# Will this change to a Trainium2 kernel pass its check?

The kernel runs 3 model parts in a row (wan, longf, mobilellm) on the 8 cores of one Trainium2 chip. It is written with Tile and Bass and kept as a source tree under src/, which a build step joins into one file. The check builds it, runs it in the instruction-level simulator with the race detector on, and compares the outputs with a reference. The source before the change passes.

## The change

~~~diff
--- a/src/common/columns.py
+++ b/src/common/columns.py
@@ -1,34 +1,35 @@
 import concourse.bass as bass
+from src.common import loads
 from src.common.arena import Buf
 from src.common.kit import BF16, F32
 def buffers(name, first, turned, last):
     return [Buf(f"{name}.rows", 256, first, turned), Buf(f"{name}.cols", 512, turned, last)]
 def begin(kit, name, vectors, engine):
-    rows, at = kit.sb(f"{name}.rows", [128, 128], BF16), 0
+    rows, at, moves = kit.sb(f"{name}.rows", [128, 128], BF16), 0, []
     if any(kit.ins[source].shape[0] % 128 for _, source, _ in vectors):
         kit.nc.vector.memset(rows[:], 0.0)
     for _, source, n in vectors:
         vector, full = kit.ins[source], kit.ins[source].shape[0] // 128
-        engine.dma_start(out=rows[at:at + full, :], in_=vector[:128 * full].rearrange("(t p) -> t p", p=128))
+        moves.append((rows[at:at + full, :], vector[:128 * full].rearrange("(t p) -> t p", p=128)))
         if full < n:
-            engine.dma_start(out=rows[at + full:at + n, :vector.shape[0] - 128 * full], in_=vector[128 * full:].unsqueeze(0))
+            moves.append((rows[at + full:at + n, :vector.shape[0] - 128 * full], vector[128 * full:].unsqueeze(0)))
         at += n
+    loads.start(kit, engine, f"{name}.rows", rows, moves)
     kit.live[f"{name}.vectors"] = vectors
 def turn(kit, name):
-    nc, vectors, rows = kit.nc, kit.live[f"{name}.vectors"], kit.live[f"{name}.rows"]
-    cols, at = kit.sb(f"{name}.cols", [128, 128], F32), 0
+    vectors, at = kit.live[f"{name}.vectors"], 0
+    cols = kit.sb(f"{name}.cols", [128, 128], F32)
     for key, _, n in vectors:
         kit.col[key] = cols[:, at:at + n]
         at += n
-    ps = kit.ps("tr", [128, 128], BF16)
-    nc.tensor.transpose(ps[:, :at], rows[:at, :], kit.const["ident"][:at, :at])
-    nc.vector.tensor_copy(out=cols[:, :at], in_=ps[:, :at])
+    turn_rows(kit, kit.live[f"{name}.rows"], cols, at)
+def turn_rows(kit, rows, cols, count):
+    ps = kit.ps("tr", [128, count], BF16)
+    kit.nc.tensor.transpose(ps[:], rows[:count, :], kit.const["ident"][:count, :count])
+    kit.nc.vector.tensor_copy(out=cols[:, :count], in_=ps[:])
 def begin_pair(kit, name, sources, pairs, engine):
     rows, at = kit.sb(f"{name}_rows", [128, 128], BF16), bass.ds(kit.pid(engine) % pairs * 128, 128)
-    for i, source in enumerate(sources):
-        engine.dma_start(out=rows[i:i + 1, :], in_=kit.ins[source][at].unsqueeze(0))
+    loads.start(kit, engine, name, rows, [(rows[i:i + 1, :], kit.ins[s][at].unsqueeze(0)) for i, s in enumerate(sources)])
 def turn_pair(kit, name, count):
-    cols, ps = kit.sb(name, [128, count], F32), kit.ps("tr", [128, count], BF16)
-    kit.nc.tensor.transpose(ps[:], kit.live[f"{name}_rows"][:count, :], kit.const["ident"][:count, :count])
-    kit.nc.vector.tensor_copy(out=cols[:], in_=ps[:])
+    turn_rows(kit, kit.live[f"{name}_rows"], kit.sb(name, [128, count], F32), count)
 
--- /dev/null
+++ b/src/common/loads.py
@@ -0,0 +1,6 @@
+def start(kit, engine, name, tile, moves):
+    sem = kit.tc.alloc_semaphore(f"load_{name}".replace(".", "_"))
+    with kit.tc.tile_critical(name=f"load_{name}", done={(sem, 16 * len(moves)): [tile]}):
+        for out, source in moves:
+            engine.dma_start(out=out, in_=source).then_inc(sem, 16)
+
--- a/src/schedule.py
+++ b/src/schedule.py
@@ -31,7 +31,7 @@
 from src.mobilellm import qkv as mobile_qkv
 RING_BYTES, LANES = 8 * 12288, 4
 LIMIT = 200 * 1024
-STAGES = ["begin", "wan.mod", "wan.norm", "wan.qkv", "wan.ckv", "wan.attend", "wan.mix", "wan.out", "wan.cross", "wan.cout",
+STAGES = ["begin", "wan.mod", "wan.norm", "wan.qkv", "wan.attend", "wan.mix", "wan.out", "wan.cross", "wan.cout",
           "wan.ffn", "longf.qkv", "wan.emit", "longf.attend", "longf.out", "longf.ffn", "mobilellm.norm", "mobilellm.qkv",
           "longf.emit", "mobilellm.attend", "mobilellm.out", "mobilellm.ffn", "mobilellm.emit", "end"]
 def _open(tc, ins, outs):
@@ -83,9 +83,7 @@
     wan_norm_in.run(kit)
     _begin_later(kit)
     wan_qkv.run(kit)
-    wan_cross_kv.run(kit)
-    wan_mod.rest(kit)
-    wan_attend.run(kit)
+    wan_attend.run(kit, wan_cross_kv.steps(kit) + wan_mod.rest(kit))
     kit.tc.no_sync_barrier()
     wan_mod.rest_arrived(kit)
     wan_mix.own_rows(kit)
--- a/src/wan/attend.py
+++ b/src/wan/attend.py
@@ -1,40 +1,9 @@
 from src.common import softmax
-from src.common.kit import ACT, ALU, BF16, F32
+from src.common.kit import ACT, BF16
 from src.common.matmul import chain
-from src.common.norms import inverse_root
-from src.common.pipeline import by_hand, skewed
+from src.common.pipeline import skewed
 from src.wan import config as c
-def _roots(kit):
-    nc, ssqs = kit.nc, kit.live["wan.ssqs"]
-    total = kit.sb("wan.ssq_sum", [128, 3, 8], F32)
-    both, gap = total[:, 0:2], total[:, 2]
-    nc.vector.tensor_tensor(out=both, in0=ssqs[:, 0:2], in1=ssqs[:, 2:4], op=ALU.add)
-    for g in (4, 6):
-        nc.vector.tensor_tensor(out=both, in0=both, in1=ssqs[:, g:g + 2], op=ALU.add)
-    nc.vector.tensor_tensor(out=gap, in0=total[:, 1], in1=total[:, 0], op=ALU.subtract)
-    r, half = kit.sb("wan.rstds", [128, 3, 4], F32), kit.live["wan.half"][:, 0:1]
-    for i, col in ((0, 4), (2, 0)):
-        cols = slice(col, col + 4)
-        nc.vector.scalar_tensor_tensor(out=r[:, i], in0=gap[:, cols], scalar=half, in1=total[:, 0, cols], op0=ALU.mult, op1=ALU.add)
-    nc.vector.tensor_scalar(out=gap, in0=gap, scalar1=half, scalar2=-1.0, op0=ALU.mult, op1=ALU.mult)
-    nc.vector.tensor_tensor(out=r[:, 1], in0=gap[:, 4:8], in1=total[:, 1, 4:8], op=ALU.add)
-    inverse_root(kit, r[:], r[:], c.D, c.EPS)
-    nc.vector.tensor_single_scalar(out=r[:, 2], in_=r[:, 2], scalar=c.SCALE, op=ALU.mult)
-    return r
-def _scale_keys(kit, r):
-    nc, rows = kit.nc, []
-    with by_hand(kit):
-        for half in range(2):
-            rows.append(kit.ps("mix", [128, c.HALF]))
-            for t in range(c.HALF_TILES):
-                diag = kit.sb("wan.diag", [128, 128], F32, t)
-                nc.vector.tensor_scalar_mul(out=diag[:], in0=kit.const["ident32"][:], scalar1=r[:, half, t:t + 1])
-                nc.tensor.matmul(rows[half][:, 128 * t:128 * t + 128], lhsT=kit.const["ones32"][:], rhs=diag[:],
-                                 start=True, stop=True)
-        for ps, name in zip(rows, ("wan.kT", "wan.kT_far")):
-            kT = kit.live[name]
-            for j in range(c.HEADS_HERE):
-                nc.vector.tensor_tensor(out=kT[:, j], in0=kT[:, j], in1=ps[:], op=ALU.mult)
+from src.wan.qkv import query_scale
 class _Attention:
     def __init__(self, kit, r):
         self.kit, self.r, self.row, self.s, self.p, self.ps, self.pT = kit, r, {}, {}, {}, {}, {}
@@ -47,7 +16,7 @@
             kit.nc.tensor.matmul(s[:, c.HALF * half:c.HALF * half + c.HALF], lhsT=q, rhs=self.kT[half][:, j, :],
                                  start=True, stop=True)
         self.p[u] = kit.sb("wan.p", [128, c.ROWS], BF16, u)
-        self.row[u] = softmax.Rows(kit, "wan", s[:], self.p[u][:], 128, self.r[:, 2, t:t + 1], u)
+        self.row[u] = softmax.Rows(kit, "wan", s[:], self.p[u][:], 128, self.r[:, t:t + 1], u)
     def weights(self, u):
         self.row[u].shift()
         self.row[u].exponentials()
@@ -61,14 +30,17 @@
         softmax.evacuate(self.kit, u, self.pT[j][:, :, 128 * t:128 * t + 128], self.ps[u][:], 2)
     def mix(self, u):
         j, t = divmod(u, 4)
-        if t < 3:
+        parts = {3: slice(0, c.HALF)} if j < 2 else {2: slice(0, 384), 3: slice(384, c.HALF)}
+        if t not in parts:
             return
-        kit, ps = self.kit, self.kit.ps("mix", [128, c.HALF])
-        chain(kit.nc, ps[:], [(self.v[i // 4][:, i % 4, 128 * j:128 * j + 128], self.pT[j][:, i, :]) for i in range(8)])
-        kit.nc.scalar.activation(out=self.mixed[:, j, :], in_=ps[:], func=ACT.Identity, bias=kit.col["wan.b_v"][:, j:j + 1])
-def run(kit):
-    r = _roots(kit)
-    _scale_keys(kit, r)
-    a = _Attention(kit, r)
-    skewed(kit, 12, [(0, a.scores), (1, a.weights), (2, a.normalize), (3, a.evacuate), (4, a.mix)])
+        kit, at, n = self.kit, parts[t], parts[t].stop - parts[t].start
+        ps = kit.ps("mix", [128, n])
+        chain(kit.nc, ps[:], [(self.v[i // 4][:, i % 4, 128 * j:128 * j + 128], self.pT[j][:, i, at]) for i in range(8)])
+        kit.nc.scalar.activation(out=self.mixed[:, j, at], in_=ps[:], func=ACT.Identity, bias=kit.col["wan.b_v"][:, j:j + 1])
+def run(kit, gaps):
+    a = _Attention(kit, query_scale(kit))
+    def fill(u):
+        if u < len(gaps):
+            gaps[u]()
+    skewed(kit, 12, [(0, a.scores), (0, fill), (1, a.weights), (2, a.normalize), (3, a.evacuate), (4, a.mix)])
 
--- a/src/wan/cross_kv.py
+++ b/src/wan/cross_kv.py
@@ -1,3 +1,4 @@
+from src.common import loads
 from src.common.kit import ACT, ALU, BF16, F32
 from src.common.matmul import chain
 from src.common.norms import inverse_root
@@ -5,38 +6,48 @@
 from src.wan import config as c
 def begin(kit):
     mem = kit.sb("wan.mem", [128, c.D], BF16)
-    kit.nc.gpsimd.dma_start(out=mem[:], in_=kit.ins["wan_mem"])
-def run(kit):
-    nc, H = kit.nc, c.HEADS_HERE
-    mem, memT = kit.live["wan.mem"], kit.sb("wan.memT", [128, c.KT, 128], BF16)
-    for g in range(3):
-        ps = kit.ps("tr", [128, 4, 128], BF16)
+    loads.start(kit, kit.nc.gpsimd, "wan.mem", mem, [(mem[:], kit.ins["wan_mem"])])
+class _Own:
+    def __init__(self, kit):
+        self.kit, self.w, self.sq = kit, None, {}
+        self.memT = kit.sb("wan.memT", [128, c.KT, 128], BF16)
+        self.k, self.v = kit.sb("wan.ck_own", [128, c.HEADS_HERE, 128], BF16), kit.sb("wan.cv_own", [128, 384], BF16)
+        self.gain = kit.sb("wan.ck_gain", [128, c.HEADS_HERE], F32)
+    def turn(self, g):
+        kit, mem, ps = self.kit, self.kit.live["wan.mem"], self.kit.ps("gap", [128, 4, 128], BF16)
         for i in range(4):
             t = 4 * g + i
-            nc.tensor.transpose(ps[:, i, :], mem[:, 128 * t:128 * t + 128], kit.const["ident"][:])
-        nc.vector.tensor_copy(out=memT[:, 4 * g:4 * g + 4, :], in_=ps[:])
-    gain = kit.sb("wan.ck_gain", [128, H], F32)
-    nc.vector.tensor_tensor(out=gain[:], in0=kit.col["wan.g_ckn"], in1=kit.col["wan.g_cqn"], op=ALU.mult)
-    own, bias = kit.sb("wan.ck_own", [128, H, 128], BF16), kit.col["wan.b_ck"]
-    w, total = kit.stream.take("wan.ck"), kit.ps("st", [128, 128])
-    for j in range(H):
-        ps = kit.ps("mm", [128, 128])
-        chain(nc, ps[:], [(w[:, t, 128 * j:128 * j + 128], memT[:, t, :]) for t in range(c.KT)])
-        nc.vector.tensor_scalar(out=own[:, j, :], in0=ps[:], scalar1=bias[:, j:j + 1], scalar2=gain[:, j:j + 1],
+            kit.nc.tensor.transpose(ps[:, i, :], mem[:, 128 * t:128 * t + 128], kit.const["ident"][:])
+        kit.nc.vector.tensor_copy(out=self.memT[:, 4 * g:4 * g + 4, :], in_=ps[:])
+    def key(self, j):
+        kit, nc, bias = self.kit, self.kit.nc, self.kit.col["wan.b_ck"]
+        if j == 0:
+            self.w = kit.stream.take("wan.ck")
+            nc.gpsimd.tensor_tensor(out=self.gain[:], in0=kit.col["wan.g_ckn"], in1=kit.col["wan.g_cqn"], op=ALU.mult)
+        ps = kit.ps("gap", [128, 128])
+        chain(nc, ps[:], [(self.w[:, t, 128 * j:128 * j + 128], self.memT[:, t, :]) for t in range(c.KT)])
+        nc.vector.tensor_scalar(out=self.k[:, j, :], in0=ps[:], scalar1=bias[:, j:j + 1], scalar2=self.gain[:, j:j + 1],
                                 op0=ALU.add, op1=ALU.mult)
-        sq = kit.sb("wan.ck_sq", [128, 128], BF16, j)
-        nc.scalar.activation(out=sq[:], in_=ps[:], func=ACT.Square, bias=bias[:, j:j + 1])
-        nc.tensor.matmul(total[:], lhsT=kit.const["ones"][:], rhs=sq[:], start=j == 0, stop=j == H - 1)
-    ssq = kit.sb("wan.ck_ssq", [128, 128], F32)
-    nc.vector.tensor_copy(out=ssq[:], in_=total[:])
-    w, ps = kit.stream.take("wan.cv"), kit.ps("mm", [128, 384])
-    chain(nc, ps[:], [(memT[:, t, :], w[:, t, :]) for t in range(c.KT)])
-    own_v = kit.sb("wan.cv_own", [128, 384], BF16)
-    nc.vector.tensor_copy(out=own_v[:], in_=ps[:])
-    ck, cv, ssqs = kit.live["wan.ck"], kit.live["wan.cv"], kit.live["wan.ck_ssqs"]
-    kit.cross.gather("wan.ckv", [
-        (ck[:].rearrange("p r j c -> p r (j c)"), own[:].rearrange("p j c -> p (j c)")), (cv[:], own_v[:]),
-        (ssqs[:].rearrange("p g h c -> p (g h) c"), ssq[:])])
+        self.sq[j] = kit.sb("wan.ck_sq", [128, 128], BF16, j)
+        nc.scalar.activation(out=self.sq[j][:], in_=ps[:], func=ACT.Square, bias=bias[:, j:j + 1])
+    def value(self):
+        kit, nc = self.kit, self.kit.nc
+        w, ps = kit.stream.take("wan.cv"), kit.ps("gap", [128, 384])
+        chain(nc, ps[:], [(self.memT[:, t, :], w[:, t, :]) for t in range(c.KT)])
+        nc.vector.tensor_copy(out=self.v[:], in_=ps[:])
+    def send(self):
+        kit, nc, total = self.kit, self.kit.nc, self.kit.ps("gap", [128, 128])
+        chain(nc, total[:], [(kit.const["ones"][:], self.sq[j][:]) for j in range(c.HEADS_HERE)])
+        ssq = kit.sb("wan.ck_ssq", [128, 128], F32)
+        nc.vector.tensor_copy(out=ssq[:], in_=total[:])
+        ck, cv, ssqs = kit.live["wan.ck"], kit.live["wan.cv"], kit.live["wan.ck_ssqs"]
+        kit.cross.gather("wan.ckv", [
+            (ck[:].rearrange("p r j c -> p r (j c)"), self.k[:].rearrange("p j c -> p (j c)")), (cv[:], self.v[:]),
+            (ssqs[:].rearrange("p g h c -> p (g h) c"), ssq[:])])
+def steps(kit):
+    own = _Own(kit)
+    return [lambda: own.turn(0), lambda: own.turn(1), lambda: own.turn(2), lambda: own.key(0), lambda: own.key(1),
+            lambda: own.key(2), own.value, own.send]
 def scale(kit):
     nc, H, ck, ssqs = kit.nc, c.HEADS_HERE, kit.live["wan.ck"], kit.live["wan.ck_ssqs"]
     rstd = kit.sb("wan.ck_rstd", [128, 2, 128], F32)
--- a/src/wan/mod.py
+++ b/src/wan/mod.py
@@ -1,16 +1,15 @@
+from src.common import loads
 from src.common.kit import ACT, ALU, BF16, F32
 from src.common.matmul import chain
 from src.wan import config as c
 TILES = 6 * c.KT
 def begin(kit):
-    nc = kit.nc
-    cond = kit.sb("wan.cond", [c.KT, 128], BF16)
-    nc.scalar.dma_start(out=cond[:], in_=kit.ins["wan_cond"][0].rearrange("(t p) -> t p", p=128))
-    bias = kit.sb("wan.mod_bias_rows", [128, 128], BF16)
-    nc.scalar.dma_start(out=bias[:TILES, :], in_=kit.ins["wan_b_mod"].rearrange("(t p) -> t p", p=128))
-def _part(kit, key, turn, out):
+    for name, source, n in (("wan.cond", kit.ins["wan_cond"][0], c.KT), ("wan.mod_bias_rows", kit.ins["wan_b_mod"], TILES)):
+        rows = kit.sb(name, [n, 128], BF16)
+        loads.start(kit, kit.nc.scalar, name, rows, [(rows[:], source.rearrange("(t p) -> t p", p=128))])
+def _part(kit, key, turn, out, group):
     nc, cond = kit.nc, kit.live["wan.condT"]
-    w, ps, own = kit.stream.take(f"wan.{key}"), kit.ps("st", [128, 3]), kit.sb("wan.mod_own", [128, 3], F32, turn)
+    w, ps, own = kit.stream.take(f"wan.{key}"), kit.ps(group, [128, 3]), kit.sb("wan.mod_own", [128, 3], F32, turn)
     for j in range(3):
         chain(nc, ps[:, j:j + 1], [(w[:, t, 128 * j:128 * j + 128], cond[:, t:t + 1]) for t in range(c.KT)])
     nc.vector.tensor_copy(out=own[:], in_=ps[:])
@@ -28,13 +27,17 @@
         at = bias[:, 12 * i:12 * i + 12]
         nc.vector.tensor_single_scalar(out=at, in_=at, scalar=1.0, op=ALU.add)
     all_ = kit.live["wan.mod_in"]
-    kit.cross.gather("wan.mod_in", [_part(kit, "mod_in", 0, all_[:])])
+    kit.cross.gather("wan.mod_in", [_part(kit, "mod_in", 0, all_[:], "st")])
     flat = all_[:].rearrange("p r f -> p (r f)")
     nc.vector.tensor_tensor(out=flat, in0=flat, in1=bias[:, :24], op=ALU.add)
     kit.col |= {"wan.shift1": flat[:, 0:12], "wan.gain1": flat[:, 12:24]}
 def rest(kit):
-    all_ = kit.live["wan.mod_rest"]
-    kit.cross.gather("wan.mod_rest", [_part(kit, f"mod_rest{i}", i + 1, all_[:, i]) for i in range(2)])
+    all_, pairs = kit.live["wan.mod_rest"], []
+    def step(i):
+        pairs.append(_part(kit, f"mod_rest{i}", i + 1, all_[:, i], "gap"))
+        if i == 1:
+            kit.cross.gather("wan.mod_rest", pairs)
+    return [lambda: step(0), lambda: step(1)]
 def rest_arrived(kit):
     flat = kit.live["wan.mod_rest"][:].rearrange("p a r f -> p (a r f)")
     kit.nc.vector.tensor_tensor(out=flat, in0=flat, in1=kit.live["wan.mod_bias"][:, 24:], op=ALU.add)
--- a/src/wan/norm_in.py
+++ b/src/wan/norm_in.py
@@ -1,4 +1,5 @@
 import concourse.bass as bass
+from src.common import loads
 from src.common.kit import ALU, BF16, F32
 from src.common.norms import affine, inverse_root
 from src.wan import config as c
@@ -8,11 +9,11 @@
     for t in range(c.HALF_TILES):
         x = kit.sb("wan.xrow", [128, c.D], BF16, t)
         kit.live[f"wan.xrow{t}"] = x
-        nc.sync.dma_start(out=x[:], in_=kit.ins["wan_x"][bass.ds(half * c.HALF + 128 * t, 128), :])
+        loads.start(kit, nc.sync, f"wan.x{t}", x, [(x[:], kit.ins["wan_x"][bass.ds(half * c.HALF + 128 * t, 128), :])])
     for i, name in enumerate(("cos", "sin")):
         rows = kit.sb("wan.trig_rows", [128, c.HALF_TILES, 64], BF16, i)
         kit.live[f"wan.{name}_rows"] = rows
-        nc.gpsimd.dma_start(out=rows[:], in_=kit.ins[f"wan_{name}"].rearrange("(t p) e -> p t e", p=128))
+        loads.start(kit, nc.gpsimd, f"wan.{name}", rows, [(rows[:], kit.ins[f"wan_{name}"].rearrange("(t p) e -> p t e", p=128))])
 def run(kit):
     nc, ident = kit.nc, kit.const["ident"]
     for i, name in enumerate(("cos", "sin")):
--- a/src/wan/plan.py
+++ b/src/wan/plan.py
@@ -6,13 +6,13 @@
 COLUMNS = [("b_q", 3), ("b_k", 3), ("g_qn", 3), ("g_kn", 3), ("b_v", 3), ("b_ck", 3), ("g_ckn", 3),
            ("g_cqn", 3), ("b_o", 12), ("b_cq", 12), ("b_co", 12), ("b_cv", 12), ("b_up", 18), ("b_down", 12)]
 BANKS = {"mm": (0, 1, 2), "tr": (3, 4), "st": (5,), "xt": (0, 1, 2, 3, 4, 5), "sc": (0, 1, 2, 3),
-         "tp": (4, 5), "mix": (6, 7), "acc": (2, 3, 4, 5, 6, 7), "up": (0, 1)}
+         "tp": (4, 5), "mix": (6,), "gap": (7,), "acc": (2, 3, 4, 5, 6, 7), "up": (0, 1)}
 def chunks():
     widths = [min(128, c.FF_HERE - at) for at in range(0, c.FF_HERE, 128)]
     return [widths[i:i + c.FF_CHUNK] for i in range(0, len(widths), c.FF_CHUNK)]
 def loads():
     out = [my_columns("wan.mod_in", "wan_w_mod", c.KT, 0, 384)]
-    out += [rows(f"wan.{n}", f"wan_w_{n}", 0, c.KT, 0, 384) for n in ("q", "k", "v", "ck", "cv")]
+    out += [rows(f"wan.{n}", f"wan_w_{n}", 0, c.KT, 0, 384) for n in ("k", "q", "v", "ck", "cv")]
     out += [my_columns(f"wan.mod_rest{i}", "wan_w_mod", c.KT, 3072 * (i + 1), 384) for i in range(2)]
     out += [rows(f"wan.{n}{i}", f"wan_w_{n}", 0, c.KT, 512 * i, 512) for n in ("o", "cq", "co") for i in range(3)]
     for i, widths in enumerate(chunks()):
@@ -23,9 +23,9 @@
 INBOX = [("wan.mod_in", [128, 8, 3], F32, "begin", "wan.norm"), ("wan.mod_rest", [128, 2, 8, 3], F32, "begin", "wan.emit"),
          ("wan.ck", [128, 8, 3, 128], BF16, "begin", "wan.cross"),
          ("wan.cv", [128, 8, 384], BF16, "begin", "wan.cross"), ("wan.ck_ssqs", [128, 4, 2, 128], F32, "begin", "wan.out"),
-         ("wan.ssqs", [128, 8, 8], F32, "begin", "wan.attend"), ("wan.kT_far", [128, 3, 512], BF16, "begin", "wan.attend"),
+         ("wan.ssqs_k", [128, 8, 4], F32, "begin", "wan.qkv"), ("wan.ssqs_q", [128, 8, 4], F32, "begin", "wan.attend"), ("wan.kT_far", [128, 3, 512], BF16, "begin", "wan.attend"),
          ("wan.v_far", [128, 4, 384], BF16, "begin", "wan.attend"), ("wan.mixes", [128, 8, 3, 64], BF16, "begin", "wan.out")]
-EXCHANGES = ["wan.mod_in", "wan.mod_rest", "wan.ckv", "wan.ssq", "wan.swap_k", "wan.swap_v", "wan.mix"]
+EXCHANGES = ["wan.mod_in", "wan.mod_rest", "wan.ckv", "wan.ssq_k", "wan.ssq_q", "wan.swap_k", "wan.swap_v", "wan.mix"]
 STAGE = [("wan.stage", [8, c.OWN, c.D])]
 INBOX_2 = [(f"wan.{n}_far", [128, c.KT, c.OWN], BF16, "wan.out", "wan.ffn") for n in ("h", "ff")]
 def buffers():
@@ -35,10 +35,10 @@
         Buf("wan.cond", 256, "begin", "wan.mod"), Buf("wan.condT", 32, "wan.mod", "wan.attend"),
         Buf("wan.mod_own", 12, "wan.mod", "wan.attend", 3),
         Buf("wan.mod_bias_rows", 256, "begin", "wan.mod"), Buf("wan.mod_bias", 288, "wan.mod", "wan.out"),
-        Buf("wan.mem", 3072, "wan.norm", "wan.ckv"), Buf("wan.memT", tile, "wan.ckv", "wan.ckv"),
-        Buf("wan.ck_own", 768, "wan.ckv", "wan.mix"), Buf("wan.cv_own", 768, "wan.ckv", "wan.mix"),
-        Buf("wan.ck_sq", 256, "wan.ckv", "wan.ckv", 3), Buf("wan.ck_ssq", 512, "wan.ckv", "wan.mix"),
-        Buf("wan.ck_gain", 12, "wan.ckv", "wan.ckv"),
+        Buf("wan.mem", 3072, "wan.norm", "wan.attend"), Buf("wan.memT", tile, "wan.attend", "wan.attend"),
+        Buf("wan.ck_own", 768, "wan.attend", "wan.mix"), Buf("wan.cv_own", 768, "wan.attend", "wan.mix"),
+        Buf("wan.ck_sq", 256, "wan.attend", "wan.attend", 3), Buf("wan.ck_ssq", 512, "wan.attend", "wan.mix"),
+        Buf("wan.ck_gain", 12, "wan.attend", "wan.attend"),
         Buf("wan.ck_rstd", 1024, "wan.mix", "wan.cross"),
         Buf("wan.xrow", 3072, "begin", "wan.norm", 4), Buf("wan.xhat", 3072, "wan.norm", "wan.norm", 2),
         Buf("wan.bn", 96, "wan.norm", "wan.norm", 4), Buf("wan.hT", 4 * tile, "wan.norm", "wan.qkv"),
@@ -47,9 +47,10 @@
         Buf("wan.pre", 1024, "wan.qkv", "wan.qkv", 3), Buf("wan.sq", 1024, "wan.qkv", "wan.qkv", 3),
         Buf("wan.rope.a", 2048, "wan.qkv", "wan.qkv", 2), Buf("wan.rope.b", 2048, "wan.qkv", "wan.qkv", 2),
         Buf("wan.qT", 3072, "wan.qkv", "wan.attend"), Buf("wan.kT", 3072, "wan.qkv", "wan.attend"),
-        Buf("wan.v", 3072, "wan.qkv", "wan.attend"), Buf("wan.ssq", 32, "wan.qkv", "wan.attend"), Buf("wan.half", 4, "begin", "wan.attend"),
-        Buf("wan.ssq_sum", 96, "wan.attend", "wan.attend"),
-        Buf("wan.rstds", 48, "wan.attend", "wan.attend"), Buf("wan.diag", 512, "wan.attend", "wan.attend", 2),
+        Buf("wan.v", 3072, "wan.qkv", "wan.attend"), Buf("wan.ssq_k", 16, "wan.qkv", "wan.attend"), Buf("wan.ssq_q", 16, "wan.qkv", "wan.attend"),
+        Buf("wan.half", 4, "begin", "wan.attend"),
+        Buf("wan.ssq_sum", 48, "wan.qkv", "wan.attend", 2),
+        Buf("wan.rstd_k", 16, "wan.qkv", "wan.qkv"), Buf("wan.rstd_q", 16, "wan.attend", "wan.attend"), Buf("wan.diag", 512, "wan.qkv", "wan.qkv", 2),
         Buf("wan.small", 16, "wan.attend", "wan.attend", 4), Buf("wan.p", 2048, "wan.attend", "wan.attend", 3),
         Buf("wan.pT", 8192, "wan.attend", "wan.attend", 2), Buf("wan.mix", 3072, "wan.attend", "wan.mix"),
         Buf("wan.xown", 3072, "wan.norm", "wan.mix"), Buf("wan.bias_o", 48, "wan.mix", "wan.out"),
--- a/src/wan/qkv.py
+++ b/src/wan/qkv.py
@@ -1,11 +1,12 @@
 from src.common import rope
 from src.common.kit import ACT, ALU, BF16, F32
 from src.common.matmul import chain
+from src.common.norms import inverse_root
 from src.common.pipeline import by_hand, skewed
 from src.wan import config as c
 class _Turned:
-    def __init__(self, kit, which, out, total, column):
-        self.kit, self.out, self.total, self.column = kit, out, total, column
+    def __init__(self, kit, which, out):
+        self.kit, self.which, self.out, self.total = kit, which, out, kit.ps("st", [128, c.HALF_TILES])
         self.w = kit.stream.take(f"wan.{which}")
         self.bias, self.gain = kit.col[f"wan.b_{which}"], kit.col[f"wan.g_{which}n"]
         self.ps, self.pre, self.sq, self.quarter = {}, {}, {}, {}
@@ -24,34 +25,59 @@
         self.quarter[j] = rope.turn(kit, "tr", self.pre[j][:], [128, c.HALF],
                                     kit.const["turn_pairs"][:].rearrange("p a b -> p (a b)"))
         for t in range(c.HALF_TILES):
-            at = self.column + t
-            kit.nc.tensor.matmul(self.total[:, at:at + 1], lhsT=self.sq[j][:, 128 * t:128 * t + 128],
-                                 rhs=kit.const["ones"][:, 0:1], start=j == 0 and at == 0,
+            kit.nc.tensor.matmul(self.total[:, t:t + 1], lhsT=self.sq[j][:, 128 * t:128 * t + 128],
+                                 rhs=kit.const["ones"][:, 0:1], start=j == 0 and t == 0,
                                  stop=j == c.HEADS_HERE - 1, skip_group_check=True)
     def combine(self, j):
         live = self.kit.live
         rope.combine(self.kit, "wan.rope", [(slice(0, 128), self.out[:, j, :])], self.pre[j][:], self.quarter[j][:], [128, c.HALF],
                      live["wan.cos"][:], live["wan.sin"][:], j)
-    def stages(self):
-        return [(0, self.product), (0, self.evacuate), (1, self.turn), (1, self.combine)]
+    def run(self):
+        kit = self.kit
+        skewed(kit, c.HEADS_HERE, [(0, self.product), (0, self.evacuate), (1, self.turn), (1, self.combine)])
+        ssq = kit.sb(f"wan.ssq_{self.which}", [128, c.HALF_TILES], F32)
+        kit.nc.vector.tensor_copy(out=ssq[:], in_=self.total[:])
+        kit.cross.gather(f"wan.ssq_{self.which}", [(kit.live[f"wan.ssqs_{self.which}"][:], ssq[:])])
 def _flat(tile):
     return tile[:].rearrange("p a b -> p (a b)")
+def _root(kit, which):
+    nc, ssqs = kit.nc, kit.live[f"wan.ssqs_{which}"]
+    total, r = kit.sb("wan.ssq_sum", [128, 3, 4], F32), kit.sb(f"wan.rstd_{which}", [128, 4], F32)
+    both, gap = total[:, 0:2], total[:, 2]
+    nc.vector.tensor_tensor(out=both, in0=ssqs[:, 0:2], in1=ssqs[:, 2:4], op=ALU.add)
+    for g in (4, 6):
+        nc.vector.tensor_tensor(out=both, in0=both, in1=ssqs[:, g:g + 2], op=ALU.add)
+    nc.vector.tensor_tensor(out=gap, in0=total[:, 1], in1=total[:, 0], op=ALU.subtract)
+    nc.vector.scalar_tensor_tensor(out=r[:], in0=gap, scalar=kit.live["wan.half"][:, 0:1], in1=total[:, 0],
+                                   op0=ALU.mult, op1=ALU.add)
+    inverse_root(kit, r[:], r[:], c.D, c.EPS)
+    return r
+def _scale_keys(kit, kT):
+    nc, r, ps = kit.nc, _root(kit, "k"), kit.ps("mm", [128, c.HALF])
+    for t in range(c.HALF_TILES):
+        diag = kit.sb("wan.diag", [128, 128], F32, t)
+        nc.vector.tensor_scalar_mul(out=diag[:], in0=kit.const["ident32"][:], scalar1=r[:, t:t + 1])
+        nc.tensor.matmul(ps[:, 128 * t:128 * t + 128], lhsT=kit.const["ones32"][:], rhs=diag[:], start=True, stop=True)
+    for j in range(c.HEADS_HERE):
+        nc.vector.tensor_tensor(out=kT[:, j], in0=kT[:, j], in1=ps[:], op=ALU.mult)
+def query_scale(kit):
+    r = _root(kit, "q")
+    kit.nc.vector.tensor_single_scalar(out=r[:], in_=r[:], scalar=c.SCALE, op=ALU.mult)
+    return r
 def run(kit):
     nc, live = kit.nc, kit.live
     qT, kT = kit.sb("wan.qT", [128, 3, c.HALF], BF16), kit.sb("wan.kT", [128, 3, c.HALF], BF16)
     v, hT = kit.sb("wan.v", [128, 4, 384], BF16), live["wan.hT"]
-    total = kit.ps("st", [128, 8])
-    skewed(kit, c.HEADS_HERE, _Turned(kit, "q", qT, total, 0).stages())
-    skewed(kit, c.HEADS_HERE, _Turned(kit, "k", kT, total, 4).stages())
-    ssq = kit.sb("wan.ssq", [128, 8], F32)
-    nc.vector.tensor_copy(out=ssq[:], in_=total[:])
-    kit.cross.gather("wan.ssq", [(live["wan.ssqs"][:], ssq[:])])
-    kit.cross.swap("wan.swap_k", [(_flat(live["wan.kT_far"]), _flat(kT))])
+    _Turned(kit, "k", kT).run()
+    _Turned(kit, "q", qT).run()
     w = kit.stream.take("wan.v")
     with by_hand(kit):
         for t in range(c.HALF_TILES):
             ps = kit.ps("mm", [128, 384])
             chain(nc, ps[:], [(hT[:, f, 128 * t:128 * t + 128], w[:, f, :]) for f in range(c.KT)])
             nc.scalar.copy(out=v[:, t, :], in_=ps[:])
+            if t == 0:
+                _scale_keys(kit, kT)
+    kit.cross.swap("wan.swap_k", [(_flat(live["wan.kT_far"]), _flat(kT))])
     kit.cross.swap("wan.swap_v", [(_flat(live["wan.v_far"]), _flat(v))])
 
~~~

## Review

The change moves begin loads into tile_critical with semaphores, splits the ssq exchange, and interleaves cross K/V and modulation steps into attention. In which order does src/schedule.py open buffers, start loads and call the Wan stages?

~~~text
$ cat -n src/schedule.py | sed -n '30,109p'
30	from src.mobilellm import plan as mobile_plan
31	from src.mobilellm import qkv as mobile_qkv
32	RING_BYTES, LANES = 8 * 12288, 4
33	LIMIT = 200 * 1024
34	STAGES = ["begin", "wan.mod", "wan.norm", "wan.qkv", "wan.ckv", "wan.attend", "wan.mix", "wan.out", "wan.cross", "wan.cout",
35	          "wan.ffn", "longf.qkv", "wan.emit", "longf.attend", "longf.out", "longf.ffn", "mobilellm.norm", "mobilellm.qkv",
36	          "longf.emit", "mobilellm.attend", "mobilellm.out", "mobilellm.ffn", "mobilellm.emit", "end"]
37	def _open(tc, ins, outs):
38	    kit = Kit(tc, tc.nc, {name: t[:] for name, t in ins.items()}, outs)
39	    bufs = [*consts.buffers(), *wan_plan.buffers(), *longf_plan.buffers(), *mobile_plan.buffers(), 
40	            *exchange.buffers(wan_plan.INBOX + wan_plan.INBOX_2 + longf_plan.INBOX + mobile_plan.INBOX)]
41	    bufs += columns.buffers("later", "wan.norm", "wan.out", "mobilellm.ffn")
42	    banks = wan_plan.BANKS | longf_plan.BANKS | mobile_plan.BANKS
43	    kit.arena = Arena(tc, STAGES, bufs, banks, RING_BYTES, LIMIT)
44	    kit.stream = Stream(kit, [*wan_plan.loads(), *longf_plan.loads(), *mobile_plan.loads()], RING_BYTES, LANES)
45	    kit.cross = Exchange(kit)
46	    kit.cross.open(wan_plan.INBOX, [], wan_plan.EXCHANGES)
47	    return kit
48	def _begin(kit):
49	    nc = kit.nc
50	    for engine in (nc.sync, nc.gpsimd):
51	        kit.pid(engine)
52	    wan_mod.begin(kit)
53	    columns.begin(kit, "wan", [(f"wan.{n}", f"wan_{n}", t) for n, t in wan_plan.COLUMNS], nc.scalar)
54	    kit.stream.run_ahead("wan.mod_in")
55	    wan_norm_in.begin(kit)
56	    kit.stream.run_ahead()
57	    consts.make(kit)
58	    positions.half(kit, "wan.half")
59	    columns.turn(kit, "wan")
60	def _begin_later(kit):
61	    nc = kit.nc
62	    wan_cross_kv.begin(kit)
63	    wan_mix.begin(kit)
64	    later = [(f"longf.{n}", f"longf_{n}", t) for n, t in longf_plan.COLUMNS]
65	    later += [(f"mobilellm.{n}", f"mobilellm_{n}", t) for n, t in mobile_plan.COLUMNS]
66	    columns.begin(kit, "later", later, nc.gpsimd)
67	    columns.begin_pair(kit, "longf.pair_bias", ["longf_b_q", "longf_b_k", "longf_b_v"], longf_config.PAIRS, nc.gpsimd)
68	    positions.begin(kit, "mobilellm", mobile_config.SEGMENTS, 2)
69	    mobile_qkv.begin(kit)
70	def _prepare_later(kit):
71	    columns.turn(kit, "later")
72	    columns.turn_pair(kit, "longf.pair_bias", 3)
73	    longf_qkv.begin(kit)
74	    longf_attend.begin(kit)
75	    positions.causal_mask(kit, "mobilellm", 128)
76	    mobile_qkv.tables(kit)
77	    mobile_qkv.zeros(kit)
78	def run(tc, ins, outs):
79	    kit = _open(tc, ins, outs)
80	    _begin(kit)
81	    wan_mod.first(kit)
82	    norms.tables(kit, kit.live["wan.silu"])
83	    wan_norm_in.run(kit)
84	    _begin_later(kit)
85	    wan_qkv.run(kit)
86	    wan_cross_kv.run(kit)
87	    wan_mod.rest(kit)
88	    wan_attend.run(kit)
89	    kit.tc.no_sync_barrier()
90	    wan_mod.rest_arrived(kit)
91	    wan_mix.own_rows(kit)
92	    wan_mix.run(kit)
93	    kit.cross.open(wan_plan.INBOX_2 + longf_plan.INBOX + mobile_plan.INBOX,
94	                   wan_plan.STAGE + longf_plan.STAGE + mobile_plan.STAGE,
95	                   ["wan.h_swap", "wan.ff_swap", "longf.x", "wan.emit", "longf.mix", "longf.h_swap", "longf.ff_swap", "mobilellm.kv",
96	                    "longf.emit", "mobilellm.h_swap", "mobilellm.ff_swap", "mobilellm.emit"])
97	    wan_cross_kv.scale(kit)
98	    wan_out.self_attention(kit)
99	    _prepare_later(kit)
100	    wan_cross.run(kit)
101	    wan_out.cross_attention(kit)
102	    wan_ffn.run(kit)
103	    norms.tables(kit, kit.live["wan.gelu"])
104	    kit.live["longf.x"] = kit.live["wan.y"][:, :longf_config.KT, wan_config.NEXT_FIRST:]
105	    longf_qkv.gather(kit)
106	    longf_qkv.run(kit)
107	    kit.tc.no_sync_barrier()
108	    y0 = wan_emit.run(kit)
109	    y0.send()
~~~

Lines 78-102 gave the stage order: _begin, wan_mod.first, tables, norm_in, _begin_later, qkv, cross_kv, rest, attend, then no_sync_barrier at line 89. How does src/common/exchange.py implement gather, swap and open, and which engines and semaphores do they use?

~~~text
$ cat -n src/common/exchange.py | sed -n '1,63p'
1	from contextlib import ExitStack
2	from concourse import mybir
3	from concourse.libnrt import TRN2_NUM_CORES_PER_NODE
4	from src.common import peers
5	from src.common.arena import Buf
6	from src.common.kit import BF16, F32
7	from src.common.shards import CHIP, CORES
8	REPEAT = "R p f -> S p R f"
9	def buffers(inbox):
10	    out = []
11	    for name, shape, dtype, first, last in inbox:
12	        size = 4 if dtype == F32 else 2
13	        for n in shape[1:]:
14	            size *= n
15	        out.append(Buf(name, size, first, last))
16	    return out
17	class Exchange:
18	    def __init__(self, kit):
19	        self.kit, self.stack, self.cc, self.sems, self.sent = kit, ExitStack(), None, {}, {}
20	    def open(self, inbox, stages, names):
21	        kit = self.kit
22	        self.close()
23	        for name, shape, dtype, *_ in inbox:
24	            kit.sb(name, shape, dtype)
25	        for name, shape in stages:
26	            kit.live[name] = kit.nc.dram_tensor(name.replace(".", "_"), shape, BF16)
27	        shared = [kit.live[name][:] for name, *_ in [*inbox, *stages]]
28	        self.cc = self.stack.enter_context(kit.tc.collective(replica_groups=CHIP, shared_outs=shared, sems=len(names)))
29	        self.sems = dict(zip(names, self.cc.sems))
30	    def close(self):
31	        self.stack.close()
32	    def _arms(self, engines=(mybir.EngineType.Pool,)):
33	        for arm in self.kit.tc.SwitchCoreId(list(engines), n=TRN2_NUM_CORES_PER_NODE):
34	            yield arm, arm.logical % CORES
35	    def words(self, name, sends):
36	        cc, sem = self.cc, self.sems[name]
37	        total = sum(cc.remote_dma_broadcast_einops(out, src, remote_sem=sem, **form) for out, src, form in sends)
38	        cc.wait_inc(sem, total, acquire=[out for out, *_ in sends])
39	    def gather(self, name, pairs, pattern=REPEAT):
40	        self.words(name, [(out, src, dict(repeat=pattern)) for out, src in pairs])
41	    def scatter(self, name, pairs, pattern, **sizes):
42	        self.words(name, [(out, src, dict(rearrange=pattern, sizes=sizes)) for out, src in pairs])
43	    def swap(self, name, moves):
44	        cc, sem = self.cc, self.sems[name]
45	        for arm, rank in self._arms():
46	            to = peers.target(arm, rank ^ 1)
47	            for dst, src in moves:
48	                cc.remote_dma(dst, src, remote_sem=sem, **to)
49	        cc.wait_inc(sem, len(moves) * peers.PAIR_ENGINES, acquire=[dst for dst, _ in moves])
50	    def send_to_0(self, name, stage, rows):
51	        cc, sem, nc = self.cc, self.sems[name], self.kit.nc
52	        self.sent[name] = self.sent.get(name, 0) + 1
53	        for arm, rank in self._arms((mybir.EngineType.Pool, mybir.EngineType.SP)):
54	            if rank:
55	                cc.remote_dma(stage[rank], rows, remote_sem=sem, **peers.target(arm, 0))
56	            else:
57	                nc.sync.dma_start(out=stage[0], in_=rows)
58	    def finish_on_0(self, name, stage, store):
59	        cc, sem, sent = self.cc, self.sems[name], self.sent[name]
60	        for arm, rank in self._arms((mybir.EngineType.Pool, mybir.EngineType.SP)):
61	            if not rank:
62	                cc.wait_inc(sem, sent * sum(peers.engines(arm, r, 0) for r in range(1, CORES)), acquire=[stage[1:]])
63	                store()
~~~

How does src/common/arena.py place buffers and banks?

~~~text
$ cat -n src/common/arena.py | sed -n '1,70p'
1	from contextlib import ExitStack
2	from dataclasses import dataclass
3	import concourse.bass as bass
4	from src.common.kit import F32
5	BANK = 2048
6	GRAIN = 32
7	@dataclass(frozen=True)
8	class Buf:
9	    name: str
10	    bytes: int
11	    first: str
12	    last: str
13	    copies: int = 1
14	    @property
15	    def slot(self):
16	        return -(-self.bytes // GRAIN) * GRAIN
17	def place(stages, bufs, base):
18	    at = {name: i for i, name in enumerate(stages)}
19	    done, out = [], {}
20	    for b in sorted(bufs, key=lambda b: (at[b.first], -b.slot * b.copies)):
21	        lo, hi, size = at[b.first], at[b.last], b.slot * b.copies
22	        assert lo <= hi, b
23	        busy = sorted((o, o + n) for o, n, x, y in done if not (y < lo or hi < x))
24	        spot = base
25	        for start, end in busy:
26	            if spot + size <= start:
27	                break
28	            spot = max(spot, end)
29	        done.append((spot, size, lo, hi))
30	        out[b.name] = spot
31	    return out, max(o + n for o, n, _, _ in done)
32	class Arena:
33	    def __init__(self, tc, stages, bufs, banks, ring_bytes, limit):
34	        self.bufs = {b.name: b for b in bufs}
35	        assert len(self.bufs) == len(bufs), "two buffers of one name"
36	        self.at, top = place(stages, bufs, ring_bytes)
37	        assert top <= limit, f"the plan needs {top} bytes per partition, {limit} are there"
38	        self.top, self.banks, self.turns = top, banks, dict.fromkeys(banks, 0)
39	        self.stack = ExitStack()
40	        self.sbuf = self.stack.enter_context(tc.tile_pool(name="arena", bufs=1))
41	        self.psum = self.stack.enter_context(tc.tile_pool(name="banks", bufs=1, space=bass.MemoryType.PSUM))
42	        self.count = 0
43	    def close(self):
44	        self.stack.close()
45	    def _name(self, name):
46	        self.count += 1
47	        return f"{name.replace('.', '_')}_{self.count}"
48	    def sb(self, name, shape, dtype, turn=0):
49	        b = self.bufs[name]
50	        return self.raw(name, shape, dtype, self.at[name] + turn % b.copies * b.slot, b.bytes)
51	    def raw(self, name, shape, dtype, offset, room):
52	        size = (4 if dtype == F32 else 2)
53	        for n in shape[1:]:
54	            size *= n
55	        assert size <= room, f"{name}: {size} bytes do not fit into {room}"
56	        name = self._name(name)
57	        return self.sbuf.tile(list(shape), dtype, offset=offset, name=name, tag=name)
58	    def ps(self, group, shape, dtype=F32):
59	        size = (4 if dtype == F32 else 2)
60	        for n in shape[1:]:
61	            size *= n
62	        run = -(-size // BANK)
63	        ring = self.banks[group]
64	        turn = self.turns[group]
65	        if turn % len(ring) + run > len(ring):
66	            turn += len(ring) - turn % len(ring)
67	        first = ring[turn % len(ring)]
68	        self.turns[group] = turn + run
69	        name = self._name("ps_" + group)
70	        return self.psum.tile(list(shape), dtype, offset=first * BANK, name=name, tag=name)
~~~

How does src/common/stream.py order the weight loads, and which slots and semaphores do they take?

~~~text
$ cat -n src/common/stream.py | sed -n '1,80p'
1	from dataclasses import dataclass
2	from typing import Callable
3	import concourse.bass as bass
4	from concourse import mybir
5	from src.common.kit import BF16
6	SYNC = mybir.DependencyInfo(mybir.DependencyClass.Sync, mybir.DependencyReason.DATA)
7	PIECES = 4
8	@dataclass(frozen=True)
9	class Load:
10	    key: str
11	    shape: tuple
12	    parts: Callable
13	def rows(key, name, k0, kts, c0, cols, last=128):
14	    def parts(kit):
15	        w, full = kit.ins[name], kts - (last < 128)
16	        out, n = [], max(1, -(-full // PIECES))
17	        for t in range(0, full, n):
18	            k = min(n, full - t)
19	            source = w[(k0 + t) * 128:(k0 + t + k) * 128, c0:c0 + cols].rearrange("(t p) c -> p t c", p=128)
20	            out.append((slice(0, 128), slice(t, t + k), source))
21	        if last < 128:
22	            first = (k0 + full) * 128
23	            out.append((slice(0, last), full, w[first:first + last, c0:c0 + cols]))
24	        return out
25	    return Load(key, (128, kts, cols), parts)
26	def my_columns(key, name, kts, c0, cols):
27	    def parts(kit):
28	        at = bass.ds(kit.pid(kit.nc.sync) * cols + c0, cols)
29	        return [(slice(0, 128), slice(0, kts), kit.ins[name][:, at].rearrange("(t p) c -> p t c", p=128))]
30	    return Load(key, (128, kts, cols), parts)
31	def pair_columns(key, names, kts, pairs):
32	    def parts(kit):
33	        at = bass.ds(kit.pid(kit.nc.sync) % pairs * 128, 128)
34	        return [(slice(0, 128), i, kit.ins[n][:, at].rearrange("(t p) c -> p t c", p=128)) for i, n in enumerate(names)]
35	    return Load(key, (128, len(names), kts, 128), parts)
36	class Stream:
37	    def __init__(self, kit, loads, ring_bytes, lanes):
38	        self.kit, self.loads, self.ring_bytes = kit, loads, ring_bytes
39	        self.index = {load.key: i for i, load in enumerate(loads)}
40	        self.begun, self.next, self.last, self.paused, self.gate = 0, 0, None, False, None
41	        self.tiles, self.live, self.at = {}, {}, 0
42	        self.sems, self.lane = [kit.tc.alloc_semaphore(f"stream{i}") for i in range(lanes)], 0
43	    def has(self, key):
44	        return key in self.index
45	    def _place(self, i):
46	        size = 2
47	        for n in self.loads[i].shape[1:]:
48	            size *= n
49	        size = -(-size // 32) * 32
50	        at = self.at if self.at + size <= self.ring_bytes else 0
51	        if any(lo < at + size and at < hi for lo, hi in self.live.values()):
52	            return None
53	        return at, at + size
54	    def _start(self, i, lo, hi):
55	        load, kit, counts, nc = self.loads[i], self.kit, {}, self.kit.nc
56	        t = kit.arena.raw(f"w_{load.key}", load.shape, BF16, lo, hi - lo)
57	        done = {}
58	        with kit.tc.tile_critical(name=f"load_{load.key}", done=done):
59	            if self.gate is not None:
60	                after, self.gate = self.gate, None
61	                kit.tc.add_manual_dep(kit.tc.active_crit_inst, after, SYNC, reason="the stream's pause")
62	            for p, f, source in load.parts(kit):
63	                sem = self.sems[self.lane % len(self.sems)]
64	                self.lane += 1
65	                counts[sem] = counts.get(sem, 0) + 16
66	                nc.sync.dma_start(out=t[p, f], in_=source).then_inc(sem, 16)
67	            done.update({(sem, n): [t] for sem, n in counts.items()})
68	        self.tiles[i], self.live[i], self.at = t, (lo, hi), hi
69	    def run_ahead(self, most=None):
70	        end = len(self.loads) if most is None else self.index[most] + 1
71	        while self.begun < end and not self.paused and (place := self._place(self.begun)):
72	            self._start(self.begun, *place)
73	            self.begun += 1
74	    def pause(self):
75	        self.paused = True
76	    def resume(self, after):
77	        self.paused, self.gate = False, after.ins.name
78	        self.run_ahead()
79	    def take(self, key, keep=False):
80	        i = self.index[key]
~~~

exchange.py lines 35-49 put gather and swap on the collective's semaphores with waits; arena.py lines 58-70 make each ps call a fresh tile at a fixed bank; stream.py lines 54-67 already use tile_critical with done. Does take in src/common/stream.py free the previous weights and refill at once?

~~~text
$ cat -n src/common/stream.py | sed -n '79,90p'
79	    def take(self, key, keep=False):
80	        i = self.index[key]
81	        assert i == self.next, (key, self.loads[self.next].key)
82	        if self.last is not None:
83	            self.free(self.last)
84	        self.run_ahead()
85	        assert i in self.tiles, f"{key} is needed while the stream pauses"
86	        self.next, self.last = i + 1, None if keep else key
87	        return self.tiles.pop(i)
88	    def free(self, key):
89	        self.live.pop(self.index[key])
90	        self.run_ahead()
~~~

take on stream.py lines 79-87 demands the loads order, and k, q, v, ck, cv, mod_rest0, mod_rest1 is the changed call order as well as the changed list. What do by_hand and skewed in src/common/pipeline.py do with the order of the instructions inside them, since the change puts weight loads, transposes and gathers inside skewed?

~~~text
$ cat -n src/common/pipeline.py | sed -n '1,10p'
1	from concourse import mybir
2	COMPUTE = frozenset({mybir.EngineType.PE, mybir.EngineType.Activation, mybir.EngineType.DVE})
3	def by_hand(kit):
4	    return kit.tc.manual_schedule(engines=set(COMPUTE))
5	def skewed(kit, n, stages):
6	    with by_hand(kit):
7	        for step in range(n + max(delay for delay, _ in stages)):
8	            for delay, stage in stages:
9	                if 0 <= step - delay < n:
10	                    stage(step - delay)
~~~

pipeline.py lines 3-10 fix the order of PE, ACT and DVE within skewed, leaving Pool and SP to the scheduler. Which docs lines state the rules for tile_critical, done, semaphore limits and GpSimd DMAs?

~~~text
$ grep -rnE 'tile_critical|done=|alloc_semaphore|manual_schedule|semaphore.*(max|limit|most|256|65535)' docs
(library or docs, not printed)
~~~

The docs search pointed to programming-models/02-tile.md lines 118-176 for critical sections. What do those lines require of done, the semaphore, the tiles listed and the engines waiting at entry?

~~~text
$ cat -n docs/trainium-docs/programming-models/02-tile.md | sed -n '116,195p'
(library or docs, not printed)
~~~

With done=, 02-tile.md line 153 has an instruction of a body wait for what came before on the tensors it accesses; where code after the section depends on what the body does with a listed tile, that code waits for the tile's value; how a GpSimd load and a later REBASE are ordered stays open. Which Wan lines claim banks through kit.ps or send through kit.cross, so that bank 7 of gap and bank 6 of mix can be checked against other users?

~~~text
$ grep -rnE 'kit\.ps\(|rope\.turn\(|kit\.cross\.(gather|swap|scatter|words)|by_hand\(|skewed\(|stream\.take' src/wan
src/wan/mix.py:18:        ps = kit.ps("tr", [128, 4, 128], BF16)
src/wan/mix.py:31:    kit.cross.scatter("wan.mix", pairs, "R p j (S r) -> S p R j r", S=CORES)
src/wan/cross_kv.py:13:        ps = kit.ps("tr", [128, 4, 128], BF16)
src/wan/cross_kv.py:21:    w, total = kit.stream.take("wan.ck"), kit.ps("st", [128, 128])
src/wan/cross_kv.py:23:        ps = kit.ps("mm", [128, 128])
src/wan/cross_kv.py:32:    w, ps = kit.stream.take("wan.cv"), kit.ps("mm", [128, 384])
src/wan/cross_kv.py:37:    kit.cross.gather("wan.ckv", [
src/wan/cross.py:10:    total = kit.ps("st", [128, 1])
src/wan/cross.py:11:    with by_hand(kit):
src/wan/cross.py:13:            w, ps = kit.stream.take(f"wan.cq{g}"), kit.ps("mm", [128, 4, c.OWN])
src/wan/cross.py:32:        s, ck = kit.ps("sc", [128, 2, 128]), kit.live["wan.ck"]
src/wan/cross.py:48:            self.out[g] = kit.ps("mix", [128, 3, c.OWN])
src/wan/cross.py:54:    skewed(kit, c.KT, [(0, a.scores), (1, a.weights), (2, a.normalize), (3, a.evacuate), (4, a.mix)])
src/wan/norm_in.py:22:        ps, out = kit.ps("tr", [128, c.HALF], BF16), kit.sb(f"wan.{name}", [128, c.HALF], BF16)
src/wan/norm_in.py:26:    banks = [kit.ps("xt", [128, 2, c.HALF], BF16) for _ in range(c.KT // 2)]
src/wan/mod.py:13:    w, ps, own = kit.stream.take(f"wan.{key}"), kit.ps("st", [128, 3]), kit.sb("wan.mod_own", [128, 3], F32, turn)
src/wan/mod.py:20:    ps = kit.ps("tr", [128, c.KT], BF16)
src/wan/mod.py:24:    ps, bias = kit.ps("tr", [128, TILES], BF16), kit.sb("wan.mod_bias", [128, TILES], F32)
src/wan/mod.py:31:    kit.cross.gather("wan.mod_in", [_part(kit, "mod_in", 0, all_[:])])
src/wan/mod.py:37:    kit.cross.gather("wan.mod_rest", [_part(kit, f"mod_rest{i}", i + 1, all_[:, i]) for i in range(2)])
src/wan/ffn.py:9:    ps = kit.ps("up", [128, c.FF_CHUNK, c.OWN])
src/wan/out_proj.py:6:        w, ps = kit.stream.take(f"wan.{name}{g}"), kit.ps("mm", [128, 4, c.OWN])
src/wan/attend.py:26:    with by_hand(kit):
src/wan/attend.py:28:            rows.append(kit.ps("mix", [128, c.HALF]))
src/wan/attend.py:45:        s, q = kit.ps("sc", [128, c.ROWS]), kit.live["wan.qT"][:, j, 128 * t:128 * t + 128]
src/wan/attend.py:66:        kit, ps = self.kit, self.kit.ps("mix", [128, c.HALF])
src/wan/attend.py:73:    skewed(kit, 12, [(0, a.scores), (1, a.weights), (2, a.normalize), (3, a.evacuate), (4, a.mix)])
src/wan/qkv.py:9:        self.w = kit.stream.take(f"wan.{which}")
src/wan/qkv.py:13:        self.ps[j], hT = self.kit.ps("mm", [128, c.HALF]), self.kit.live["wan.hT"]
src/wan/qkv.py:24:        self.quarter[j] = rope.turn(kit, "tr", self.pre[j][:], [128, c.HALF],
src/wan/qkv.py:43:    total = kit.ps("st", [128, 8])
src/wan/qkv.py:44:    skewed(kit, c.HEADS_HERE, _Turned(kit, "q", qT, total, 0).stages())
src/wan/qkv.py:45:    skewed(kit, c.HEADS_HERE, _Turned(kit, "k", kT, total, 4).stages())
src/wan/qkv.py:48:    kit.cross.gather("wan.ssq", [(live["wan.ssqs"][:], ssq[:])])
src/wan/qkv.py:49:    kit.cross.swap("wan.swap_k", [(_flat(live["wan.kT_far"]), _flat(kT))])
src/wan/qkv.py:50:    w = kit.stream.take("wan.v")
src/wan/qkv.py:51:    with by_hand(kit):
src/wan/qkv.py:53:            ps = kit.ps("mm", [128, 384])
src/wan/qkv.py:56:    kit.cross.swap("wan.swap_v", [(_flat(live["wan.v_far"]), _flat(v))])
~~~

src/wan/cross.py line 48 also claims the mix group that now has one bank. Does cross.py free each out tile before it claims the next one?

~~~text
$ cat -n src/wan/cross.py | sed -n '1,54p'
1	from src.common import softmax
2	from src.common.kit import ACT, ALU, BF16, F32
3	from src.common.matmul import chain
4	from src.common.norms import inverse_root
5	from src.common.pipeline import by_hand, skewed
6	from src.wan import config as c
7	def _queries(kit):
8	    nc, xb, bias = kit.nc, kit.live["wan.xb"], kit.col["wan.b_cq"]
9	    qT, sq = kit.sb("wan.cqT", [128, c.KT, c.OWN], BF16), kit.sb("wan.cq_sq", [128, c.KT, c.OWN], BF16)
10	    total = kit.ps("st", [128, 1])
11	    with by_hand(kit):
12	        for g in range(3):
13	            w, ps = kit.stream.take(f"wan.cq{g}"), kit.ps("mm", [128, 4, c.OWN])
14	            for i in range(4):
15	                chain(nc, ps[:, i, :], [(w[:, t, 128 * i:128 * i + 128], xb[:, t, :]) for t in range(c.KT)])
16	            for i in range(4):
17	                h = 4 * g + i
18	                nc.vector.tensor_scalar_add(out=qT[:, h, :], in0=ps[:, i, :], scalar1=bias[:, h:h + 1])
19	                nc.scalar.activation(out=sq[:, h, :], in_=ps[:, i, :], func=ACT.Square, bias=bias[:, h:h + 1])
20	        chain(nc, total[:], [(sq[:, h, :], kit.const["ones"][:, 0:1]) for h in range(c.KT)])
21	        scale = kit.sb("wan.cq_rstd", [128, 1], F32)
22	        inverse_root(kit, scale[:], total[:], c.D, c.EPS)
23	        nc.vector.tensor_single_scalar(out=scale[:], in_=scale[:], scalar=c.SCALE, op=ALU.mult)
24	    return qT, scale
25	class _Attention:
26	    def __init__(self, kit):
27	        self.kit, self.row, self.p, self.ps, self.pT, self.out = kit, {}, {}, {}, {}, {}
28	        self.qT, self.scale = _queries(kit)
29	        self.mixed = kit.sb("wan.cmix", [128, c.KT, c.OWN], BF16)
30	    def scores(self, h):
31	        kit, (g, j) = self.kit, divmod(h, 3)
32	        s, ck = kit.ps("sc", [128, 2, 128]), kit.live["wan.ck"]
33	        kit.nc.tensor.matmul(s[:], lhsT=self.qT[:, h, :], rhs=ck[:, 2 * g:2 * g + 2, j, :], start=True, stop=True)
34	        self.p[h] = kit.sb("wan.cp", [128, 256], BF16, h)
35	        self.row[h] = softmax.Rows(kit, "wan.cs", s[:].rearrange("p a b -> p (a b)"), self.p[h][:], 128, self.scale[:, 0:1], h)
36	    def weights(self, h):
37	        self.row[h].shift()
38	        self.row[h].exponentials()
39	    def normalize(self, h):
40	        self.row[h].normalize()
41	        self.ps[h] = softmax.turned(self.kit, "tp", self.p[h], 128, 2, 128)
42	    def evacuate(self, h):
43	        self.pT[h] = self.kit.sb("wan.cpT", [128, 2, 128], BF16, h)
44	        softmax.evacuate(self.kit, h, self.pT[h][:], self.ps[h][:], 2)
45	    def mix(self, h):
46	        kit, (g, j), cv = self.kit, divmod(h, 3), self.kit.live["wan.cv"]
47	        if j == 0:
48	            self.out[g] = kit.ps("mix", [128, 3, c.OWN])
49	        out = self.out[g][:, j, :]
50	        chain(kit.nc, out, [(cv[:, 2 * g + i, 128 * j:128 * j + 128], self.pT[h][:, i, :]) for i in range(2)])
51	        kit.nc.scalar.activation(out=self.mixed[:, h, :], in_=out, func=ACT.Identity, bias=kit.col["wan.b_cv"][:, h:h + 1])
52	def run(kit):
53	    a = _Attention(kit)
54	    skewed(kit, c.KT, [(0, a.scores), (1, a.weights), (2, a.normalize), (3, a.evacuate), (4, a.mix)])
~~~

cross.py lines 45-51 read each out slice on ACT right after its chain, in written order ahead of the next group's claim of the bank. Which lines of src/ define BANKS or claim a bank group, since schedule.py line 42 merges three dictionaries and a later one could replace mix or gap?

~~~text
$ grep -rnE 'BANKS|"mix": |"gap"|kit\.ps\("|tp"|: \([0-9, ]+\)' src
src/wan/mix.py:18:        ps = kit.ps("tr", [128, 4, 128], BF16)
src/wan/cross_kv.py:13:        ps = kit.ps("tr", [128, 4, 128], BF16)
src/wan/cross_kv.py:21:    w, total = kit.stream.take("wan.ck"), kit.ps("st", [128, 128])
src/wan/cross_kv.py:23:        ps = kit.ps("mm", [128, 128])
src/wan/cross_kv.py:32:    w, ps = kit.stream.take("wan.cv"), kit.ps("mm", [128, 384])
src/wan/cross.py:10:    total = kit.ps("st", [128, 1])
src/wan/cross.py:13:            w, ps = kit.stream.take(f"wan.cq{g}"), kit.ps("mm", [128, 4, c.OWN])
src/wan/cross.py:32:        s, ck = kit.ps("sc", [128, 2, 128]), kit.live["wan.ck"]
src/wan/cross.py:41:        self.ps[h] = softmax.turned(self.kit, "tp", self.p[h], 128, 2, 128)
src/wan/cross.py:48:            self.out[g] = kit.ps("mix", [128, 3, c.OWN])
src/wan/norm_in.py:22:        ps, out = kit.ps("tr", [128, c.HALF], BF16), kit.sb(f"wan.{name}", [128, c.HALF], BF16)
src/wan/norm_in.py:26:    banks = [kit.ps("xt", [128, 2, c.HALF], BF16) for _ in range(c.KT // 2)]
src/wan/plan.py:8:BANKS = {"mm": (0, 1, 2), "tr": (3, 4), "st": (5,), "xt": (0, 1, 2, 3, 4, 5), "sc": (0, 1, 2, 3),
src/wan/plan.py:9:         "tp": (4, 5), "mix": (6, 7), "acc": (2, 3, 4, 5, 6, 7), "up": (0, 1)}
src/wan/mod.py:13:    w, ps, own = kit.stream.take(f"wan.{key}"), kit.ps("st", [128, 3]), kit.sb("wan.mod_own", [128, 3], F32, turn)
src/wan/mod.py:20:    ps = kit.ps("tr", [128, c.KT], BF16)
src/wan/mod.py:24:    ps, bias = kit.ps("tr", [128, TILES], BF16), kit.sb("wan.mod_bias", [128, TILES], F32)
src/wan/ffn.py:9:    ps = kit.ps("up", [128, c.FF_CHUNK, c.OWN])
src/wan/out_proj.py:6:        w, ps = kit.stream.take(f"wan.{name}{g}"), kit.ps("mm", [128, 4, c.OWN])
src/wan/attend.py:28:            rows.append(kit.ps("mix", [128, c.HALF]))
src/wan/attend.py:45:        s, q = kit.ps("sc", [128, c.ROWS]), kit.live["wan.qT"][:, j, 128 * t:128 * t + 128]
src/wan/attend.py:56:        self.ps[u] = softmax.turned(self.kit, "tp", self.p[u], 128, 8, 128)
src/wan/attend.py:66:        kit, ps = self.kit, self.kit.ps("mix", [128, c.HALF])
src/wan/qkv.py:13:        self.ps[j], hT = self.kit.ps("mm", [128, c.HALF]), self.kit.live["wan.hT"]
src/wan/qkv.py:43:    total = kit.ps("st", [128, 8])
src/wan/qkv.py:53:            ps = kit.ps("mm", [128, 384])
src/mobilellm/plan.py:6:BANKS = {"bmm": (0, 1, 2), "bsc": (0, 1, 2, 3), "btp": (4, 5), "bmix": (6, 7), "bacc": (4, 5, 6, 7), "bup": (0, 1, 2, 3)}
src/mobilellm/ffn.py:8:    ps = kit.ps("bup", [128, c.FF_CHUNK, c.N])
src/mobilellm/out_proj.py:6:    acc = kit.ps("bacc", [128, c.KT, c.N])
src/mobilellm/attend.py:12:        s, q = kit.ps("bsc", [128, c.KEYS]), live["mobilellm.q"][:, i].rearrange("p b n -> p (b n)")
src/mobilellm/attend.py:24:        self.ps[i] = softmax.turned(self.kit, "btp", self.p[i], 128, 4, 128)
src/mobilellm/attend.py:30:        out = kit.ps("bmix", [128, 128])
src/mobilellm/qkv.py:23:        ps = kit.ps("tr", [128, c.N], BF16)
src/mobilellm/qkv.py:35:    ps, pre = kit.ps("bmm", [128, 3, c.N]), kit.sb("mobilellm.pre", [128, 3, c.N], BF16, turn)
src/mobilellm/qkv.py:52:    ps = kit.ps("bmm", [128, 384])
src/schedule.py:42:    banks = wan_plan.BANKS | longf_plan.BANKS | mobile_plan.BANKS
src/common/columns.py:23:    ps = kit.ps("tr", [128, 128], BF16)
src/common/columns.py:31:    cols, ps = kit.sb(name, [128, count], F32), kit.ps("tr", [128, count], BF16)
src/common/emit.py:7:        ps = kit.ps("tr", [128, 4, 128], BF16)
src/common/norms.py:13:    ps = kit.ps("st", [128, n])
(50 lines in all)
~~~

Does any line of src/longf name a stage, mix, gap or bank group that the change alters?

~~~text
$ grep -rnE 'BANKS|wan\.ckv|"mix"|"gap"|ps\(|turned\(|ssq' src/longf
src/longf/plan.py:7:BANKS = {"lmm": (0, 1, 2), "lqkv": (0, 1, 2, 3), "lsc": (0, 1), "ltp": (2, 3), "lmix": (4, 5, 6, 7), "lacc": (6, 7),
src/longf/ffn.py:8:    hid, ps = kit.sb(f"longf.hid_{rows.which}", [128, c.FF_CHUNK, c.N], BF16, i), kit.ps("lup", [128, c.FF_CHUNK, c.N])
src/longf/out_proj.py:8:    w, ps = kit.stream.take("longf.o"), kit.ps("lmm", [128, c.KT, c.N])
src/longf/attend.py:17:        self.sums = [kit.ps("lmix", [128, 2, 512]) for _ in range(2)]
src/longf/attend.py:23:        s, n = kit.ps("lsc", [128, 384]), 128 * len(self.tiles(t))
src/longf/attend.py:37:        self.ps[u] = softmax.turned(self.kit, "ltp", self.p[u], 128, len(self.tiles(u // 2)), 128)
src/longf/qkv.py:21:    ps, at = kit.ps("lqkv", [128, 2, 512]), 0
src/longf/qkv.py:41:        ps = kit.ps("ltp", [128, c.TILES, 128], BF16)
~~~

src/longf names no mix or gap group; the room under LIMIT stays unsummed. The hazards were load semaphores, bank sharing, order of engines and exchange order. What result does the check give for the changed kernel?

## Verdict

1. The change moves start loads into tile_critical sections, splits the ssq exchange, scales keys before the swap, and puts cross K/V and modulation steps inside attention.
2. Loads: ordinary DMAs had Tile's waits. Each section now lists its tile at 16 times its DMAs on its own semaphore. 02-tile.md line 153 gives the waits of the body's instructions on their own tensors (the memset included) and those of later readers, and line 175 the GpSimd rule, so a partial count does not release a reader. stream.py lines 54-67 already use done=, on lane semaphores that the weight loads share.
3. REBASE: the order of the GpSimd start loads, such as cos and sin, against a later one stays open, likely harmless.
4. Banks: mix is 6, gap is 7. Each gap step writes on PE and is read before the next step in written order. cross.py lines 45-51 read each slice on ACT after its chain, in written order ahead of the next group's claim of the mix bank. LongF and MobileLLM name neither mix nor gap.
5. Exchange: traced order is ssq_k, ssq_q, swap_k, swap_v. Key scaling needs ssq_k, which needs no later send, so no cycle appears. Each core's own key root is the same sum as before; the far keys now arrive already scaled by their own core.
6. Stream order k, q, v, ck, cv, mod_rest matches take's assertion, stream.py line 81.
7. Open: the memory total and the number of free semaphores were not summed; both likely suffice.

Forecast: passes.

## The check

~~~text
tile_stack_wan_longf_mobilellm.py: 45 modules, 1695 lines
Relative error of output 0 in the simulator: 2.250e-03
Relative error of output 1 in the simulator: 4.442e-03
Relative error of output 2 in the simulator: 5.182e-03
1 passed
~~~

## What the pass rests on

The check printed a pass with errors of 2.250e-03 to 5.182e-03. The listing of the tile in done is likely the guard that lets readers of the start loads wait. Which lines of lib say when RaceCondition is raised, and when a read of SBUF is refused as uninitialized?

~~~text
$ grep -rnE 'RaceCondition|uninitialized|potentially conflicting' lib/concourse
(library or docs, not printed)
~~~

Which lines of src now hold done and the calls of loads.start?

~~~text
$ grep -rnE 'done=|loads\.start' src
src/wan/cross_kv.py:9:    loads.start(kit, kit.nc.gpsimd, "wan.mem", mem, [(mem[:], kit.ins["wan_mem"])])
src/wan/norm_in.py:12:        loads.start(kit, nc.sync, f"wan.x{t}", x, [(x[:], kit.ins["wan_x"][bass.ds(half * c.HALF + 128 * t, 128), :])])
src/wan/norm_in.py:16:        loads.start(kit, nc.gpsimd, f"wan.{name}", rows, [(rows[:], kit.ins[f"wan_{name}"].rearrange("(t p) e -> p t e", p=128))])
src/wan/mod.py:9:        loads.start(kit, kit.nc.scalar, name, rows, [(rows[:], source.rearrange("(t p) -> t p", p=128))])
src/common/stream.py:58:        with kit.tc.tile_critical(name=f"load_{load.key}", done=done):
src/common/columns.py:17:    loads.start(kit, engine, f"{name}.rows", rows, moves)
src/common/columns.py:32:    loads.start(kit, engine, name, rows, [(rows[i:i + 1, :], kit.ins[s][at].unsqueeze(0)) for i, s in enumerate(sources)])
src/common/loads.py:3:    with kit.tc.tile_critical(name=f"load_{name}", done={(sem, 16 * len(moves)): [tile]}):
~~~

src/common/loads.py line 3 lists the tile at 16 times the number of moves. Without the tile in that list, does the race detector or the read check end the run?

The entry in done at src/common/loads.py line 3 makes later readers of each start tile wait until the load's own semaphore reaches 16 times the number of moves. With an empty list the same increments are listed for no tile, so Tile falls back on the drains of the issuing engine, and 02-tile.md lines 121 and 169 say that these do not wait for a DMA. Readers such as the PE transpose of wan.cond can then run while the DMA is in flight, and the race detector should report an unordered read and write.

~~~diff
--- a/src/common/loads.py
+++ b/src/common/loads.py
@@ -1,6 +1,6 @@
 def start(kit, engine, name, tile, moves):
     sem = kit.tc.alloc_semaphore(f"load_{name}".replace(".", "_"))
-    with kit.tc.tile_critical(name=f"load_{name}", done={(sem, 16 * len(moves)): [tile]}):
+    with kit.tc.tile_critical(name=f"load_{name}", done={(sem, 16 * len(moves)): []}):
         for out, source in moves:
             engine.dma_start(out=out, in_=source).then_inc(sem, 16)
 
~~~

A data race is likely: the build should pass with a warning on kept drains, and the race detector should raise RaceCondition on a tile of the start loads, likely wan.cond, mod_bias_rows or wan.rows, in the first reads.

~~~text
tile_stack_wan_longf_mobilellm.py: 45 modules, 1695 lines
Relative error of output 0 in the simulator: 2.250e-03
Relative error of output 1 in the simulator: 4.442e-03
Relative error of output 2 in the simulator: 5.182e-03
1 passed
~~~

The run passed with the tile unlisted, so the listing is not shown to be needed; the run does not show why. The next candidate is the written order of the attention gaps, where key(0) follows turn(2). Does a read of memT ahead of its last third fail?

In the list that steps returns in src/wan/cross_kv.py, turn(0), turn(1) and turn(2) each write four of the twelve slices of wan.memT, and key(0) multiplies over every slice. In the changed list all three turns stand before key(0). With key(0) ahead of turn(2), its chain reads slices 8 to 11 of memT before turn(2) is written, and the read check should refuse those bytes as unwritten or as another tensor's.

~~~diff
--- a/src/wan/cross_kv.py
+++ b/src/wan/cross_kv.py
@@ -46,7 +46,7 @@
             (ssqs[:].rearrange("p g h c -> p (g h) c"), ssq[:])])
 def steps(kit):
     own = _Own(kit)
-    return [lambda: own.turn(0), lambda: own.turn(1), lambda: own.turn(2), lambda: own.key(0), lambda: own.key(1),
+    return [lambda: own.turn(0), lambda: own.turn(1), lambda: own.key(0), lambda: own.turn(2), lambda: own.key(1),
             lambda: own.key(2), own.value, own.send]
 def scale(kit):
     nc, H, ck, ssqs = kit.nc, c.HEADS_HERE, kit.live["wan.ck"], kit.live["wan.ck_ssqs"]
~~~

A bad read is likely: the build should pass, and the simulator should stop on a matmul of key(0) that reads wan.memT, with the message on uninitialized or potentially conflicting bytes; no RaceCondition and no deadlock is likely.

~~~text
tile_stack_wan_longf_mobilellm.py: 45 modules, 1695 lines
E   concourse.bass_interp.WorkerFailure: Worker process crashed during simulation: 2 (exit code 1), 3 (exit code 1), 4 (exit code 1), 6 (exit code 1), 7 (exit code 1)
E   Worker 2 raised RuntimeError: Attempt to read data for sbuf tensor wan_memT_131_1081 (id: 105) accessed memory that's potentially conflicting with
E     - wan_pre_101_650 (debug: Some(OpDebugInfo(OpDebugInfoData { op_name: None, tensorizer_id: None, filename: Some("tile_stack_wan_longf_mobilellm.py"), lineno: Some(109), bass_funcname: Some("common_arena__Arena.raw"), kernel_name: Some("test_tile_stack_wan_longf_mobilellm:timed_kernel"), 
E    [len(self.mem_ids) = 390]
E   caused by RuntimeError: in instruction I-1149: OpDebugInfo(OpDebugInfoData { op_name: None, tensorizer_id: None, filename: Some("tile_stack_wan_longf_mobilellm.py"), lineno: Some(372), bass_funcname: Some("common_matmul__chain"), kernel_name: Some("test_tile_stack_wan_longf_mobilellm:timed_kernel"), 
E   (The other workers' errors are in this exception's `raised`, and on stderr.)
1 failed
~~~

## Why

In src/wan/cross_kv.py, turn(0), turn(1) and turn(2) fill wan.memT before key(0) reads every slice of it. The second try put key(0) ahead of turn(2), and the read check stopped worker 2 in an instruction of chain: its read of wan_memT met bytes that conflicted with wan_pre. The runs do not isolate why the loads, banks or exchanges hold.

The first try slipped in applying lines 121 and 169 of 02-tile.md: done= stayed and the semaphore was still listed. By line 160, with done=, an access to a tensor that the body writes and done= leaves out waits for all earlier work. The pass agrees with this but does not isolate it.

To carry away: with all twelve slices of wan.memT written before the first key product the kernel passed, and with four written after it the kernel failed.

Read before the verdict: src/schedule.py:30-109, src/common/exchange.py:1-63, src/common/arena.py:1-70, src/common/stream.py:1-80, src/common/stream.py:79-90, src/common/pipeline.py:1-10, docs/trainium-docs/programming-models/02-tile.md:116-195, src/wan/cross.py:1-54.
